# Will this change to a Trainium2 kernel pass its check?

The kernel runs 3 model parts in a row (pe, gru, lumina) on the 8 cores of one Trainium2 chip. It is written with Tile and Bass and kept as a source tree under src/, which a build step joins into one file. The check builds it, runs it in the instruction-level simulator with the race detector on, and compares the outputs with a reference. The source before the change passes.

## The change

~~~diff
--- a/src/lumina/load.py
+++ b/src/lumina/load.py
@@ -4,9 +4,11 @@
     sp = nc.sync
     k = {"cond": stream.load(sp, t["lvrow"][:, :], ins["lumina_cond"][0, :].rearrange("(c p) -> c p", p=128))}
     k["b_mod"] = [stream.load(sp, t["bmod"][32 * n : 32 * n + 1, :], ins["lumina_b_mod"][c.W * n : c.W * n + c.W].partition_broadcast(1)) for n in range(3)]
+    k["w_mod"] = [w_mod(nc, t, ins, stream, m) for m in range(2)]
+    return k
+def w_mod(nc, t, ins, stream, m):
     w = ins["lumina_w_mod"].rearrange("(c p) n -> p c n", p=128)
-    k["w_mod"] = [stream.load(sp, t["w_mod"][:, 4 * m : 4 * m + 4, :], w[:, 4 * m : 4 * m + 4, :]) for m in range(3)]
-    return k
+    return stream.load(nc.sync, t["w_mod"][:, 4 * m : 4 * m + 4, :], w[:, 4 * m : 4 * m + 4, :])
 def projections(nc, t, ins, stream):
     sp = nc.sync
     k = {"lqkv": []}
--- a/src/pe/back.py
+++ b/src/pe/back.py
@@ -1,4 +1,5 @@
 from src.common.sems import Sems, close
+from src.common.warm import warm
 from src.lumina import load as l_load
 from src.lumina import mod
 from src.pe import ln_m, load, proj
@@ -8,21 +9,23 @@
     done = {}
     a.used.clear()
     with tc.tile_critical(name="pe_back", done=done):
+        mod.turn_cond(nc, a, t, k, s, stream, tk)
         ln_m.vectors(nc, a, t, k, s, stream, tk)
+        mod.product(nc, a, t, s, stream, tk, range(12))
+        mod.bias(nc, a, t, s, stream, tk)
+        warm(nc, a, t, 8, 6)
         proj.project(nc, a, t, s, "g")
         proj.project(nc, a, t, s, "e")
-        mod.turn_cond(nc, a, t, k, s, stream, tk)
-        mod.product(nc, a, t, s, stream, tk, range(6))
+        warm(nc, a, t, 8, 6)
+        ln_m.fold_mix(nc, a, t, k, s)
         ln_m.transpose(nc, a, t, k, s, "g")
-        ln_m.fold_mix(nc, a, t, k, s)
-        mod.product(nc, a, t, s, stream, tk, range(6, 12))
-        mod.bias(nc, a, t, s, stream, tk)
+        warm(nc, a, t, 5, 6)
         ln_m.transpose(nc, a, t, k, s, "e")
+        mod.silu(nc, a, t, s)
         ln_m.store_vectors(nc, a, t, s)
-        mod.silu(nc, a, t, s)
+        mod.store(nc, a, t, s)
         for own in "ge":
             ln_m.store(nc, a, t, s, nc.scalar, own)
-        mod.store(nc, a, t, s)
         proj.prepare(nc, t, s, stream, tk)
         for n in range(2):
             proj.add(nc, a, t, s, "g", n)
@@ -38,9 +41,9 @@
         ln_m.store(nc, a, t, s, nc.vector, "e")
         for own in "ge":
             ln_m.rstd(nc, t, k, s, own)
+        s.pj.wait(nc.sync, 1)
+        tk["w_down"] = load.down(nc, t, ins, stream, 0) + tk["w_down"]
         s.pj.wait(nc.sync, 3)
         tk |= l_load.projections(nc, t, ins, stream)
-        s.md.wait(nc.sync, 1)
-        tk["w_down"] = load.down(nc, t, ins, stream, 0) + tk["w_down"]
         close(nc, a, s, done, "dve act pe pool", [(s.mv, ["modv", 3])], most=s.h2)
 
--- a/src/pe/front.py
+++ b/src/pe/front.py
@@ -86,6 +86,7 @@
         tk.update(load.first(nc, t, ins, stream))
         nc.scalar.preload_act_table_set("natural_log_exp_and_others")
         tk.update(load.second(nc, t, s, ins, stream, tk))
+        tk.update(l_load.modulation(nc, t, ins, stream))
         for i in range(c.TILES):
             ln_a.rstd(nc, t, k, s, i)
         pe(PE)
@@ -94,8 +95,8 @@
         attention.programs(nc, a, t, k, s, late)
         s.vv.wait(nc.sync, 5)
         s.ro.wait(nc.sync, 12)
+        tk["w_mod"].append(l_load.w_mod(nc, t, ins, stream, 2))
         tk["w_down"] = load.down(nc, t, ins, stream, 1)
-        tk.update(l_load.modulation(nc, t, ins, stream))
         proj.fold_scale(nc, t, s, stream, tk)
         close(nc, a, s, done, "dve act pe pool", [(s.fg, ["flag", "send"])])
     return tk
--- a/src/pe/ln_m.py
+++ b/src/pe/ln_m.py
@@ -29,6 +29,7 @@
         s.fi.up(norm.fold_in(nc, mv(t, "e")))
 def fold_mix(nc, a, t, k, s):
     s.fi.wait(nc.tensor, 1)
+    s.vec.wait(nc.tensor, 1)
     s.fm.up(norm.fold_mix(nc, a.bank(3, 2), k.mix2, mv(t, "e")))
 def fold_out(nc, a, t, s):
     s.fm.wait(nc.vector, 1)
--- a/src/pe/load.py
+++ b/src/pe/load.py
@@ -30,17 +30,17 @@
     for ticket in tk["w"] + tk["cs"] + tk["gb"] + tk["bqk"] + [tk["bv"]]:
         stream.need(nc.sync, ticket)
     k["vec"] = [stream.load(nc.sync, t["vrow"][row : row + n, :], ins[name].rearrange("(c p) -> c p", p=128)) for name, row, n in VECS]
+    w_o, w_up = (ins[n].rearrange("(c p) n -> p c n", p=128) for n in ("pe_w_o", "pe_w_up"))
+    k["w_o"] = [stream.load(nc.sync, t["w_o"][:, 4 * m : 4 * m + 4, :], w_o[:, 4 * m : 4 * m + 4, :]) for m in range(2)]
+    for half in range(2):
+        k["w_up", half] = [stream.load(nc.sync, t[f"w_up{half}"][:, 2 * m : 2 * m + 2, :], w_up[:, 2 * m : 2 * m + 2, 2048 * half : 2048 * half + 2048]) for m in range(4)]
     k["bc"] = [stream.load(nc.sync, t["bc_g"][:, j, :], ins[name][:].partition_broadcast(128)) for j, name in enumerate(BC)]
     k["bc_e"] = []
     for n in range(2):
         for ticket in k["bc"]:
             stream.need(nc.sync, ticket)
         k["bc_e"].append(stream.load(nc.sync, t["bc_e"][64 * n : 64 * n + 64, :, :], t["bc_g"][64 * n : 64 * n + 64, :, 512 * n : 512 * n + 512]))
-    w_o, w_up = (ins[n].rearrange("(c p) n -> p c n", p=128) for n in ("pe_w_o", "pe_w_up"))
-    k["w_o"] = [stream.load(nc.sync, t["w_o"][:, 4 * m : 4 * m + 4, :], w_o[:, 4 * m : 4 * m + 4, :]) for m in range(2)]
     s.hr.wait(nc.sync, c.TILES)
-    for half in range(2):
-        k["w_up", half] = [stream.load(nc.sync, t[f"w_up{half}"][:, 2 * m : 2 * m + 2, :], w_up[:, 2 * m : 2 * m + 2, 2048 * half : 2048 * half + 2048]) for m in range(4)]
     return k
 def down(nc, t, ins, stream, part):
     w = ins["pe_w_down"].rearrange("(c p) n -> p c n", p=128)
--- a/src/schedule.py
+++ b/src/schedule.py
@@ -28,6 +28,7 @@
     nc.vector.memset(t["V"][:, :, 64:128], 1.0)
     k.early(nc)
     k.sums(nc)
+    tc.no_sync_barrier()
     stream = Stream(tc)
     def before_mix():
         tk = front.section(tc, a, t, k, ins, stream)
~~~

## Review

The change moves loads inside the front section and inside the back section, reorders matmuls and adds warm-up work in the back section, and adds a barrier in src/schedule.py. What order of sections does src/schedule.py set, what stands around the line where the barrier is inserted, and where can the memory placement be located?

~~~text
$ cat -n src/schedule.py | sed -n '1,64p'
1	from src.common import exchange, order
2	from src.common.arena import Arena
3	from src.common.consts import Consts
4	from src.common.first import to_first
5	from src.common.sems import Sems
6	from src.common.stream import Stream
7	from src.gru import out as gru_out
8	from src.gru import section as gru_section
9	from src.gru.plan import PLAN as GRU_PLAN
10	from src.lumina import attention_true_max as l_true_max
11	from src.lumina import mod, sections
12	from src.lumina import out as l_out
13	from src.lumina.plan import EARLY as LUMINA_EARLY
14	from src.lumina.plan import PLAN as LUMINA_PLAN
15	from src.pe import attention_true_max, back, front, load, mlp_section
16	from src.pe import out as pe_out
17	from src.pe.plan import PLAN as PE_PLAN
18	def run(tc, ins, outs):
19	    nc = tc.nc
20	    Sems.start()
21	    a = Arena(nc)
22	    k = Consts(tc, a)
23	    t = a.place(PE_PLAN)
24	    a.place(LUMINA_EARLY)
25	    a.place(GRU_PLAN)
26	    a.place(LUMINA_PLAN)
27	    nc.vector.memset(t["ones"][:, :], 1.0)
28	    nc.vector.memset(t["V"][:, :, 64:128], 1.0)
29	    k.early(nc)
30	    k.sums(nc)
31	    stream = Stream(tc)
32	    def before_mix():
33	        tk = front.section(tc, a, t, k, ins, stream)
34	        tc.no_sync_barrier()
35	        pid = nc.sync.partition_id()
36	        load.own_rows(nc, t, ins, pid)
37	        attention_true_max.again(tc, a, t, k)
38	        return tk, pid
39	    tk, pid = exchange.scatter(tc, [(t["recv"][:, :, :], t["send"][:, :, :])], body=before_mix)
40	    back.section(tc, a, t, k, ins, stream, tk)
41	    every = mod.gather(tc, t)
42	    mlp_section.section(tc, a, t, k, ins, stream, tk, every)
43	    tc.no_sync_barrier()
44	    pid_act = nc.scalar.partition_id()
45	    y0, y1 = pe_out.buffers(nc), gru_out.buffer(nc)
46	    to_first(tc, pe_out.sends_g(t, y0[0]), [y0[0][:, :]], "y0")
47	    tc.no_sync_barrier()
48	    exchange.gather(tc, t["hn_all"][:, :, :, :], t["hn_own"][:, :, :], "R p q i -> S p R q i", hold=True,
49	                    body=lambda: gru_section.section(tc, a, t, k, ins, stream, tk, every))
50	    tc.no_sync_barrier()
51	    to_first(tc, pe_out.sends_e(t, y0[1]) + gru_out.sends(t, y1), [y0[1][:, :], y1[:, :]], "y1")
52	    flag = l_true_max.load_flag(nc, t)
53	    def before_heads():
54	        sections.attend(tc, a, t, k, stream, tk)
55	        l_true_max.again(tc, a, t, k, flag)
56	    exchange.scatter(tc, [(t["lrecv"][:, :, :, :], t["lsend"][:, :, :, :])], "R p S n i -> S p R n i", before_heads)
57	    sections.project(tc, a, t, k, stream, tk)
58	    arrived = exchange.gather(tc, t["lh2_all"][:, :, :, :], t["lh2_own"][:, :, :], "R p q i -> S p R q i")
59	    for store in (*pe_out.store(nc, y0, outs[0], pid == 0), nc.sync.dma_start(out=outs[1][:, :], in_=y1[:, :], cond=pid == 0)):
60	        order.behind(tc, store, arrived, "output stores run beside lumina's MLP, not beside its exchanges")
61	    sections.feed_forward(tc, a, t, k, stream, tk)
62	    exchange.scatter(tc, [(t["lpr"][:, u, :], t[f"lps{u}"][:, :]) for u in range(2)], "R (S i) f -> S (R i) f")
63	    l_out.send(tc, t, lambda: sections.finish(tc, a, t, k))
64	    l_out.store(nc, t, outs[2], (pid == 0, pid_act == 0))
~~~

src/schedule.py places PE_PLAN, LUMINA_EARLY, GRU_PLAN and LUMINA_PLAN. src/pe/back.py is one of the changed files. What is its order before the change?

~~~text
$ cat -n src/pe/back.py | sed -n '1,45p'
1	from src.common.sems import Sems, close
2	from src.lumina import load as l_load
3	from src.lumina import mod
4	from src.pe import ln_m, load, proj
5	def section(tc, a, t, k, ins, stream, tk):
6	    nc = tc.nc
7	    s = Sems(tc, "pb", own="h2 mv fin", pe="vt ct md mb pj fm tr", act="vec cs", dve="pp px xa st ag fi fo hr", pool="ve rs")
8	    done = {}
9	    a.used.clear()
10	    with tc.tile_critical(name="pe_back", done=done):
11	        ln_m.vectors(nc, a, t, k, s, stream, tk)
12	        proj.project(nc, a, t, s, "g")
13	        proj.project(nc, a, t, s, "e")
14	        mod.turn_cond(nc, a, t, k, s, stream, tk)
15	        mod.product(nc, a, t, s, stream, tk, range(6))
16	        ln_m.transpose(nc, a, t, k, s, "g")
17	        ln_m.fold_mix(nc, a, t, k, s)
18	        mod.product(nc, a, t, s, stream, tk, range(6, 12))
19	        mod.bias(nc, a, t, s, stream, tk)
20	        ln_m.transpose(nc, a, t, k, s, "e")
21	        ln_m.store_vectors(nc, a, t, s)
22	        mod.silu(nc, a, t, s)
23	        for own in "ge":
24	            ln_m.store(nc, a, t, s, nc.scalar, own)
25	        mod.store(nc, a, t, s)
26	        proj.prepare(nc, t, s, stream, tk)
27	        for n in range(2):
28	            proj.add(nc, a, t, s, "g", n)
29	            ln_m.stats(nc, t, s, "g", n)
30	        ln_m.aggregate(nc, t, s, "g")
31	        proj.add(nc, a, t, s, "e")
32	        ln_m.stats(nc, t, s, "e")
33	        ln_m.aggregate(nc, t, s, "e")
34	        ln_m.normalize(nc, t, s, "g")
35	        ln_m.fold_out(nc, a, t, s)
36	        ln_m.store(nc, a, t, s, nc.vector, "g")
37	        ln_m.normalize(nc, t, s, "e")
38	        ln_m.store(nc, a, t, s, nc.vector, "e")
39	        for own in "ge":
40	            ln_m.rstd(nc, t, k, s, own)
41	        s.pj.wait(nc.sync, 3)
42	        tk |= l_load.projections(nc, t, ins, stream)
43	        s.md.wait(nc.sync, 1)
44	        tk["w_down"] = load.down(nc, t, ins, stream, 0) + tk["w_down"]
45	        close(nc, a, s, done, "dve act pe pool", [(s.mv, ["modv", 3])], most=s.h2)
~~~

src/pe/back.py runs vectors, both projections, then turn_cond and product in one critical section; the waits for pj at 3 and md at 1 on nc.sync stand in it directly. What banks, signals and waits do turn_cond, product, bias and silu in src/lumina/mod.py use?

~~~text
$ cat -n src/lumina/mod.py | sed -n '1,44p'
1	from concourse import mybir
2	from src.common import exchange
3	from src.common.arena import F32
4	from src.lumina import config as c
5	AF = mybir.ActivationFunctionType
6	ALU = mybir.AluOpType
7	def turn_cond(nc, a, t, k, s, stream, tk):
8	    stream.need(nc.tensor, tk["cond"])
9	    s.ct.up(nc.tensor.transpose(a.bank_bf(6, 12), t["lvrow"][:, :], k.ident[0:12, 0:12]))
10	def product(nc, a, t, s, stream, tk, chunks):
11	    s.cs.wait(nc.tensor, 1)
12	    for ch in chunks:
13	        stream.need(nc.tensor, tk["w_mod"][ch // 4])
14	        for n in range(3):
15	            last = nc.tensor.matmul(a.bank(7, c.W, rows=slice(32 * n, 32 * n + 1)), lhsT=t["condb"][:, ch : ch + 1], rhs=t["w_mod"][:, ch, c.W * n : c.W * n + c.W], start=ch == 0, stop=False)
16	    if ch == c.K - 1:
17	        s.md.up(last)
18	def silu(nc, a, t, s):
19	    s.ct.wait(nc.scalar, 1)
20	    s.cs.up(nc.scalar.activation(t["condb"][:, :], a.bank_bf(6, 12), AF.Silu))
21	def bias(nc, a, t, s, stream, tk):
22	    for n in range(3):
23	        row = slice(32 * n, 32 * n + 1)
24	        stream.need(nc.tensor, tk["b_mod"][n])
25	        last = nc.tensor.matmul(a.bank(7, c.W, rows=row), lhsT=t["ones"][row, 0:1], rhs=t["bmod"][row, :], start=False, stop=True)
26	    s.mb.up(last)
27	def store(nc, a, t, s):
28	    s.mb.wait(nc.scalar, 1)
29	    for n in range(3):
30	        row = slice(32 * n, 32 * n + 1)
31	        s.mv.up(nc.scalar.copy(t["modv"][row, :], a.bank(7, c.W, rows=row)))
32	def gather(tc, t):
33	    every = tc.nc.dram_tensor("mod_all", [8, 3, c.W], F32)
34	    exchange.gather(tc, every[:, :, :], t["modv"][0:65:32, :], "R p f -> S R p f")
35	    return every[:, :, :]
36	def columns(nc, a, t, k, s, stream, ticket):
37	    stream.need(nc.tensor, ticket)
38	    s.mt.up(nc.tensor.transpose(a.bank(0, 72), t["modrow"][:, :], k.ident32[0:72, 0:72]))
39	def store_columns(nc, a, t, s):
40	    s.mt.wait(nc.vector, 1)
41	    ps = a.bank(0, 72)
42	    nc.vector.tensor_copy(t["modT"][:, :], ps)
43	    nc.vector.tensor_copy(t["modb"][:, :], ps)
44	    s.mc.up(nc.vector.tensor_scalar(t["scaleT"][:, :], ps, 1.0, None, ALU.add))
~~~

src/lumina/mod.py shows product waiting on cs from silu on nc.scalar, silu waiting on ct, product and bias accumulating in bank 7 from rows 0, 32 and 64, and turn_cond writing bank 6. Which engines and waits do vectors, transpose, fold_mix, store_vectors and store in src/pe/ln_m.py use, and what banks?

~~~text
$ cat -n src/pe/ln_m.py | sed -n '1,80p'
1	from concourse import mybir
2	from src.common import norm
3	from src.pe import config as c
4	from src.pe.proj import OWN, bc
5	AF = mybir.ActivationFunctionType
6	ALU = mybir.AluOpType
7	SLOT = {"g": 10, "e": 11}
8	def vectors(nc, a, t, k, s, stream, tk):
9	    for ticket in tk["vec"]:
10	        stream.need(nc.tensor, ticket)
11	    s.vt.up(nc.tensor.transpose(a.bank_bf(3, 48, at=64), t["vrow"][:, :], k.ident[0:48, 0:48]))
12	def store_vectors(nc, a, t, s):
13	    s.vt.wait(nc.scalar, 1)
14	    s.vec.up(nc.scalar.copy(t["vec"][:, :], a.bank_bf(3, 48, at=64)))
15	def mv(t, own):
16	    return t["mv"][0 : OWN[own], SLOT[own], :]
17	def rs(t, own):
18	    return t["rs"][0 : OWN[own], SLOT[own] : SLOT[own] + 1]
19	def stats(nc, t, s, own, n=0):
20	    s.xa.wait(nc.vector, n + 1 if own == "g" else 3)
21	    raw = t["raw"][0 : OWN[own], SLOT[own] - 10, 6 * n : 6 * n + 6]
22	    s.st.up(nc.vector.bn_stats(out=raw, in_=t["xb_" + own][:, 512 * n : 512 * n + 512]))
23	def aggregate(nc, t, s, own):
24	    parts = 2 if own == "g" else 1
25	    s.st.wait(nc.vector, 2 if own == "g" else 3)
26	    s.ag.up(nc.vector.bn_aggr(out=mv(t, own), in_=t["raw"][0 : OWN[own], SLOT[own] - 10, 0 : 6 * parts]))
27	    if own == "e":
28	        s.ag.wait(nc.vector, 2)
29	        s.fi.up(norm.fold_in(nc, mv(t, "e")))
30	def fold_mix(nc, a, t, k, s):
31	    s.fi.wait(nc.tensor, 1)
32	    s.fm.up(norm.fold_mix(nc, a.bank(3, 2), k.mix2, mv(t, "e")))
33	def fold_out(nc, a, t, s):
34	    s.fm.wait(nc.vector, 1)
35	    s.fo.up(nc.vector.tensor_copy(mv(t, "e"), a.bank(3, 2)))
36	    s.fo.wait(nc.vector, 1)
37	    s.fo.up(norm.fold_out(nc, mv(t, "e")))
38	def rstd(nc, t, k, s, own):
39	    if own == "g":
40	        s.ag.wait(nc.gpsimd, 1)
41	    else:
42	        s.fo.wait(nc.gpsimd, 2)
43	    s.rs.up(norm.rstd(nc, mv(t, own)[:, 1:2], rs(t, own), k.mhalf[0 : OWN[own], 0:1], c.EPS, s.ve, 1.0 if own == "g" else -1.0))
44	def normalize(nc, t, s, own):
45	    s.rs.wait(nc.vector, 1 if own == "g" else 2)
46	    s.hr.up(norm.normalize(nc, t["h2_" + own][:, :], t["xb_" + own][:, :], mv(t, own)[:, 0:1], rs(t, own)))
47	def transpose(nc, a, t, k, s, own):
48	    h = t["h2_" + own]
49	    if own == "g":
50	        s.hr.wait(nc.tensor, 1)
51	        for ch in range(c.K):
52	            ps = a.bank_bf(4 + ch // 5, 96, at=128 * (ch % 5))
53	            last = nc.tensor.transpose(ps, h[:, 128 * ch : 128 * ch + 128], k.ident[0:96, 0:96])
54	            if ch in (4, 7):
55	                s.tr.up(last)
56	    else:
57	        s.hr.wait(nc.tensor, 2)
58	        s.fo.wait(nc.tensor, 1)
59	        for j in range(4):
60	            last = nc.tensor.transpose(a.bank_bf(3 - j // 2, 128, at=128 * (j % 2)), h[:, 128 * j : 128 * j + 128], k.ident)
61	            if j % 2:
62	                s.tr.up(last)
63	def scale(nc, t, s, eng, ch, out, ps):
64	    g, b = t["vec"][:, ch : ch + 1], t["vec"][:, 8 + ch : 9 + ch]
65	    if eng is nc.scalar:
66	        s.h2.up(eng.activation(out, ps, AF.Identity, bias=b, scale=g))
67	    else:
68	        s.h2.up(eng.tensor_scalar(out, ps, g, b, ALU.mult, ALU.add))
69	def store(nc, a, t, s, eng, own):
70	    on_act = eng is nc.scalar
71	    s.vec.wait(eng, 1)
72	    if own == "g":
73	        s.tr.wait(eng, 2 if on_act else 1)
74	        for ch in range(5, 8) if on_act else range(5):
75	            scale(nc, t, s, eng, ch, t["h2T"][:, ch, 0:96], a.bank_bf(4 + ch // 5, 96, at=128 * (ch % 5)))
76	    else:
77	        s.tr.wait(eng, 4 if on_act else 3)
78	        for j in range(2, 4) if on_act else range(2):
79	            for f in range(2):
80	                scale(nc, t, s, eng, 4 * f + j, t["h2T"][:, 4 * f + j, 96:160], a.bank_bf(3 - j // 2, 64, at=128 * (j % 2) + 64 * f))
~~~

src/pe/ln_m.py shows fold_mix waiting on fi and writing bank 3, vectors also in bank 3, transpose in banks 2 to 5, and store on both engines waiting on vec. Which banks do the two projections use, and what signals does src/pe/proj.py raise and wait for?

~~~text
$ cat -n src/pe/proj.py | sed -n '1,38p'
1	from concourse import mybir
2	from src.pe import config as c
3	ALU = mybir.AluOpType
4	OWN = {"g": 96, "e": 128}
5	def bc(t, own, j):
6	    return t["bc_" + own][0 : OWN[own], j, :]
7	def fold_scale(nc, t, s, stream, tk):
8	    s.ro.wait(nc.gpsimd, 12)
9	    stream.need(nc.gpsimd, tk["bc"][0])
10	    for ch in range(c.K):
11	        stream.need(nc.gpsimd, tk["w_o"][ch // 4])
12	        s.wo.up(nc.gpsimd.tensor_tensor(out=t["w_o"][:, ch, :], in0=t["w_o"][:, ch, :], in1=t["bc_g"][:, 0, :], op=ALU.mult))
13	def prepare(nc, t, s, stream, tk):
14	    v = nc.vector
15	    for ticket in tk["bc"] + tk["bc_e"]:
16	        stream.need(v, ticket)
17	    for i, own in enumerate("ge"):
18	        tmp, xb = t["bb_" + own][:, :], t["xb_" + own][:, :]
19	        s.pp.up(v.tensor_tensor(out=tmp, in0=bc(t, own, 0), in1=bc(t, own, 1), op=ALU.mult))
20	        s.pp.wait(v, i + 1)
21	        s.px.up(v.tensor_tensor(out=xb, in0=t["xo_" + own][:, :], in1=tmp, op=ALU.add))
22	def project(nc, a, t, s, own):
23	    if own == "g":
24	        for n in range(2):
25	            for ch in range(8):
26	                last = nc.tensor.matmul(a.bank(n, rows=slice(0, 96)), lhsT=t["recv"][:, ch, 0 : c.G], rhs=t["w_o"][:, ch, 512 * n : 512 * n + 512], start=ch == 0, stop=ch == 7)
27	            s.pj.up(last)
28	    else:
29	        for ch in range(8):
30	            for n in range(2):
31	                last = nc.tensor.matmul(a.bank(2, rows=slice(64 * n, 64 * n + 64)), lhsT=t["recv"][:, ch, c.G :], rhs=t["w_o"][:, ch, 512 * n : 512 * n + 512], start=ch == 0, stop=ch == 7)
32	        s.pj.up(last)
33	def add(nc, a, t, s, own, n=0):
34	    s.pj.wait(nc.vector, n + 1 if own == "g" else 3)
35	    s.px.wait(nc.vector, 1 if own == "g" else 2)
36	    rows, cols = slice(0, OWN[own]), slice(512 * n, 512 * n + 512)
37	    xb = t["xb_" + own][:, cols]
38	    s.xa.up(nc.vector.tensor_tensor(out=xb, in0=a.bank(n if own == "g" else 2, rows=rows), in1=xb, op=ALU.add))
~~~

src/pe/proj.py shows projections in banks 0 to 2 reading recv and w_o with pj raised three times. In src/common/, what does warm contain, line by line, so that its bank can be checked?

~~~text
$ grep -rnE . src/common/warm.py
1:def warm(nc, a, t, n, bank=7, times=4):
2:    ones = t["ones"][:, :].unsqueeze(1).broadcast_to([128, times, 128])
3:    for _ in range(n):
4:        nc.tensor.matmul(a.bank(bank, 128 * times).rearrange("p (n c) -> p n c", n=times), lhsT=t["ones"][:, :], rhs=ones, start=True, stop=True)
~~~

src/common/warm.py shows warm writing the given bank with start and stop set. Where does src/pe/plan.py place w_down, w_o, w_up0, w_up1, vrow, bc_g and recv, and what shares their bytes?

~~~text
$ cat -n src/pe/plan.py | sed -n '1,63p'
1	from src.common.arena import BF, F32, I32
2	PLAN = {
3	    "x": ("A", 0, (128, 10, 1024), BF),
4	    "hT": ("A", 20480, (128, 8, 1280), BF),
5	    "wraw": ("A", 40960, (128, 3, 8, 128), BF),
6	    "wqkv": ("A", 47104, (128, 3, 8, 128), BF),
7	    "hrow0": ("A", 53248, (128, 1024), BF),
8	    "hrow1": ("A", 55296, (128, 1024), BF),
9	    "hrow2": ("D", 30720, (128, 1024), BF),
10	    "qk0": ("A", 57344, (128, 2, 1280), BF),
11	    "csrow": ("A", 62464, (128, 2, 10, 32), BF),
12	    "w_down": ("A", 0, (128, 32, 1024), BF),
13	    "w_up0": ("B", 0, (128, 8, 2048), BF),
14	    "w_up1": ("B", 32768, (128, 8, 2048), BF),
15	    "w_o": ("C", 0, (128, 8, 1024), BF),
16	    "csdup": ("D", 19456, (128, 2, 10, 128), BF),
17	    "vec": ("D", 3136, (128, 48), F32),
18	    "gain": ("D", 3328, (128, 8), F32),
19	    "bqk": ("D", 3872, (128, 2), BF),
20	    "gb_a": ("D", 3424, (128, 2, 8), BF),
21	    "mv": ("D", 3456, (128, 16, 2), F32),
22	    "rs": ("D", 3584, (128, 16), F32),
23	    "beff": ("D", 3648, (128, 4), F32),
24	    "raw": ("D", 3680, (128, 2, 12), F32),
25	    "ksm": ("D", 3776, (128, 8), F32),
26	    "fm": ("D", 3808, (128, 8), F32),
27	    "flag": ("D", 3840, (1, 1), I32),
28	    "fmx": ("D", 2912, (128, 2, 3), F32),
29	    "cosT": ("D", 4096, (128, 1280), BF),
30	    "sinT": ("D", 6656, (128, 1280), BF),
31	    "QA": ("D", 9216, (128, 1280), BF),
32	    "QB": ("D", 11776, (128, 1280), BF),
33	    "KA": ("D", 28160, (128, 1280), BF),
34	    "KB": ("D", 61440, (128, 1280), BF),
35	    "V": ("D", 14336, (128, 10, 192), BF),
36	    "bvrow": ("D", 18176, (1, 128), BF),
37	    "bvraw": ("D", 18432, (1, 128), BF),
38	    "sq0": ("D", 25600, (128, 512), BF),
39	    "sq1": ("D", 26624, (128, 512), BF),
40	    "rope_tmp": ("D", 32768, (128, 2, 512), BF),
41	    "PT": ("D", 19456, (128, 3, 1024), BF),
42	    "nmx": ("D", 27648, (128, 10, 2), BF),
43	    "rc": ("D", 30720, (128, 2, 256), F32),
44	    "cl": ("D", 32768, (128, 2, 256), F32),
45	    "send": ("D", 34816, (128, 8, 160), BF),
46	    "recv": ("D", 37376, (128, 8, 160), BF),
47	    "xo_g": ("D", 39936, (96, 1024), BF),
48	    "xo_e": ("D", 41984, (128, 512), BF),
49	    "bc_g": ("D", 43008, (128, 4, 1024), BF),
50	    "bc_e": ("D", 51200, (128, 4, 512), BF),
51	    "xb_g": ("D", 55296, (96, 1024), F32),
52	    "xb_e": ("D", 59392, (128, 512), F32),
53	    "h2T": ("D", 61440, (128, 8, 160), BF),
54	    "ones": ("D", 64000, (128, 128), BF),
55	    "vrow": ("D", 64256, (48, 128), BF),
56	    "hid": ("D", 4096, (128, 32, 160), BF),
57	    "bb_g": ("D", 19456, (96, 1024), F32),
58	    "bb_e": ("D", 23552, (128, 512), F32),
59	    "h2_g": ("D", 25600, (96, 1024), BF),
60	    "h2_e": ("D", 27648, (128, 512), BF),
61	    "y_g": ("D", 28672, (96, 1024), BF),
62	    "y_e": ("D", 30720, (128, 512), BF),
63	}
~~~

src/pe/plan.py puts w_down at A 0 to 65536, over x, hT, wraw, wqkv, hrow0, hrow1, qk0 and csrow; w_up0 and w_up1 fill B and w_o sits at C 0 to 16384. Where does src/lumina/plan.py put w_mod, lvrow, condb, bmod and modv, and what else lies on those bytes?

~~~text
$ cat -n src/lumina/plan.py | sed -n '1,72p'
1	from src.common.arena import BF, F32, I32
2	EARLY = {
3	    "w_mod": ("A", 0, (128, 12, 1152), BF),
4	    "modv": ("D", 14336, (65, 384), F32),
5	    "bmod": ("D", 64512, (65, 384), BF),
6	    "lvrow": ("D", 18688, (12, 128), BF),
7	    "condb": ("D", 18944, (128, 12), BF),
8	    "lwraw": ("C", 0, (128, 12, 576), BF),
9	    "lgrow": ("C", 13824, (3, 128), BF),
10	    "lcs": ("C", 14080, (128, 2, 2, 32), BF),
11	    "lcsdup": ("C", 14336, (128, 2, 2, 128), BF),
12	    "modrow": ("C", 15360, (72, 128), F32),
13	    "cosL": ("C", 15872, (128, 256), BF),
14	    "sinL": ("D", 18944, (128, 256), BF),
15	    "modT": ("D", 15104, (128, 72), F32),
16	    "scaleT": ("D", 15392, (128, 72), F32),
17	    "modb": ("D", 15680, (128, 72), BF),
18	    "lbias": ("D", 3904, (128, 16), F32),
19	    "lgv": ("D", 3968, (128, 4), F32),
20	    "lraw": ("D", 4000, (128, 12), F32),
21	    "lmv": ("D", 4064, (128, 4), F32),
22	    "lbv": ("D", 64512, (1, 192), BF),
23	    "lgp": ("D", 64256, (1, 128), BF),
24	    "lgs": ("D", 3008, (1, 4), BF),
25	    "lsb": ("D", 2944, (128, 4), F32),
26	    "lflag": ("D", 2976, (1, 1), I32),
27	    "lwqkv": ("D", 31744, (128, 6, 576), BF),
28	}
29	PLAN = {
30	    "lw_oa": ("A", 0, (128, 8, 1536), BF),
31	    "lw_ob": ("A", 24576, (128, 4, 1536), BF),
32	    "lw_gate": ("A", 36864, (128, 12, 512), BF),
33	    "lw_up": ("A", 49152, (128, 12, 512), BF),
34	    "lw_down": ("C", 0, (128, 4, 1536), BF),
35	    "mod2": ("D", 4096, (128, 384), F32),
36	    "mod3": ("D", 5632, (128, 384), F32),
37	    "mod4": ("D", 7168, (128, 384), F32),
38	    "mod5": ("D", 8704, (128, 384), F32),
39	    "lt32": ("D", 10240, (128, 384), F32),
40	    "lxm": ("D", 11776, (128, 384), F32),
41	    "lh1": ("D", 13312, (128, 384), BF),
42	    "hn_own": ("B", 0, (128, 6, 32), BF),
43	    "hn_all": ("C", 12288, (128, 8, 6, 32), BF),
44	    "hn2": ("B", 3456, (128, 6, 256), BF),
45	    "lqg": ("B", 6528, (128, 3, 256), BF),
46	    "lsq": ("B", 8064, (128, 3, 256), BF),
47	    "lq0": ("B", 9600, (128, 3, 256), BF),
48	    "lrs": ("B", 11136, (128, 3, 256), BF),
49	    "ltmp": ("B", 12672, (128, 3, 256), BF),
50	    "lrope": ("B", 14208, (128, 3, 256), BF),
51	    "lk2": ("B", 15744, (64, 256), BF),
52	    "lV": ("B", 16256, (128, 2, 320), BF),
53	    "lP": ("B", 17536, (128, 3, 2, 256), BF),
54	    "lln": ("B", 59392, (128, 768), F32),
55	    "lnmx": ("B", 20640, (128, 4), BF),
56	    "lnmT": ("B", 20672, (128, 256), BF),
57	    "lrc": ("B", 21696, (128, 3, 256), F32),
58	    "lsend": ("B", 24768, (128, 8, 2, 32), BF),
59	    "lrecv": ("B", 25792, (128, 8, 2, 32), BF),
60	    "lrb": ("B", 26816, (128, 4, 32), BF),
61	    "lmodh": ("B", 27648, (128, 384), F32),
62	    "lh2": ("B", 29184, (128, 384), BF),
63	    "lh2_own": ("B", 29952, (128, 12, 32), BF),
64	    "lh2_all": ("B", 30720, (128, 8, 12, 32), BF),
65	    "lsg": ("B", 36864, (128, 4, 256), F32),
66	    "lhid": ("B", 40960, (128, 4, 256), BF),
67	    "lps0": ("B", 43008, (128, 1536), BF),
68	    "lps1": ("B", 46080, (128, 1536), BF),
69	    "lpr": ("B", 49152, (128, 2, 1536), BF),
70	    "lout": ("B", 55296, (128, 2, 1536), BF),
71	    "ly": ("B", 64512, (128, 384), BF),
72	}
~~~

src/lumina/plan.py puts w_mod at A 0 to 27648, over x at A 0 to 20480 and the start of hT; its thirds of 9216 bytes end at 9216, 18432 and 27648, so the first two lie over x tiles 0 to 8. In the diff, src/pe/front.py waits for vv 5 and ro 12 on nc.sync before the w_down load, which also order the third w_mod part in the new placement. What do load.first, load.second, down and own_rows in src/pe/load.py load, where does the hr wait stand, and what does w_down part 0 cover?

~~~text
$ cat -n src/pe/load.py | sed -n '1,47p'
1	from concourse import bass
2	from src.common import rope
3	from src.pe import config as c
4	VECS = (("pe_g_m", 0, 8), ("pe_b_m", 8, 8), ("pe_b_up", 16, 32))
5	BC = ("pe_ls_a", "pe_b_o", "pe_ls_m", "pe_b_down")
6	def first(nc, t, ins, stream):
7	    k = {"w": [], "cs": []}
8	    sp, pool = nc.sync, nc.gpsimd
9	    x = ins["pe_x"].rearrange("(n p) d -> p n d", p=128)
10	    weights = {0: (1, "pe_w_k"), 1: (0, "pe_w_q"), 2: (2, "pe_w_v")}
11	    for i in range(c.TILES):
12	        k["x", i] = stream.load(sp, t["x"][:, i, :], x[:, i, :])
13	        if i in weights:
14	            m, name = weights[i]
15	            k["w"].append(stream.load(sp, t["wraw"][:, m, :, :], ins[name].rearrange("(p j) n -> p j n", j=8)))
16	        if i in (3, 4):
17	            k["cs"] += rope.load(stream, sp, ins[("pe_cos", "pe_sin")[i - 3]], t["csrow"], i - 3, ((0, 4), (512, 4), (1024, 2)))
18	    k["gb"] = [stream.load(pool, t["gb_a"][:, j, :], ins[name].rearrange("(p j) -> p j", j=8)) for j, name in enumerate(("pe_g_a", "pe_b_a"))]
19	    k["bqk"] = [stream.load(pool, t["bqk"][:, j : j + 1], ins[name].rearrange("(p o) -> p o", o=1)) for j, name in enumerate(("pe_b_q", "pe_b_k"))]
20	    k["bv"] = stream.load(pool, t["bvraw"][:, :], ins["pe_b_v"][:].partition_broadcast(1))
21	    return k
22	def own_rows(nc, t, ins, pid):
23	    g = ins["pe_x"][c.FIRST :, :].rearrange("(t s) d -> t s d", t=c.STEPS)
24	    for s in range(c.STEPS):
25	        nc.sync.dma_start(out=t["xo_g"][16 * s : 16 * s + 16, :], in_=g[s, bass.ds(pid * 16, 16), :])
26	    for n in range(2):
27	        nc.sync.dma_start(out=t["xo_e"][64 * n : 64 * n + 64, :], in_=ins["pe_x"][bass.ds(pid * 64, 64), 512 * n : 512 * n + 512])
28	def second(nc, t, s, ins, stream, tk):
29	    k = {}
30	    for ticket in tk["w"] + tk["cs"] + tk["gb"] + tk["bqk"] + [tk["bv"]]:
31	        stream.need(nc.sync, ticket)
32	    k["vec"] = [stream.load(nc.sync, t["vrow"][row : row + n, :], ins[name].rearrange("(c p) -> c p", p=128)) for name, row, n in VECS]
33	    k["bc"] = [stream.load(nc.sync, t["bc_g"][:, j, :], ins[name][:].partition_broadcast(128)) for j, name in enumerate(BC)]
34	    k["bc_e"] = []
35	    for n in range(2):
36	        for ticket in k["bc"]:
37	            stream.need(nc.sync, ticket)
38	        k["bc_e"].append(stream.load(nc.sync, t["bc_e"][64 * n : 64 * n + 64, :, :], t["bc_g"][64 * n : 64 * n + 64, :, 512 * n : 512 * n + 512]))
39	    w_o, w_up = (ins[n].rearrange("(c p) n -> p c n", p=128) for n in ("pe_w_o", "pe_w_up"))
40	    k["w_o"] = [stream.load(nc.sync, t["w_o"][:, 4 * m : 4 * m + 4, :], w_o[:, 4 * m : 4 * m + 4, :]) for m in range(2)]
41	    s.hr.wait(nc.sync, c.TILES)
42	    for half in range(2):
43	        k["w_up", half] = [stream.load(nc.sync, t[f"w_up{half}"][:, 2 * m : 2 * m + 2, :], w_up[:, 2 * m : 2 * m + 2, 2048 * half : 2048 * half + 2048]) for m in range(4)]
44	    return k
45	def down(nc, t, ins, stream, part):
46	    w = ins["pe_w_down"].rearrange("(c p) n -> p c n", p=128)
47	    return [stream.load(nc.sync, t["w_down"][:, 4 * m : 4 * m + 4, :], w[:, 4 * m : 4 * m + 4, :]) for m in range(4 * part, 4 * part + 4)]
~~~

src/pe/load.py shows w_down part 0 at chunks 0 to 15, which is A 0 to 32768, hence over all of w_mod, and hr waited for with c.TILES before the moved w_mod load. The first two thirds of w_mod now follow the hr wait in load.second and cover x tiles 0 to 8. Which instructions in src/pe/ln_a.py read x, and which one raises hr, per tile?

~~~text
$ cat -n src/pe/ln_a.py | sed -n '1,65p'
1	from concourse import mybir
2	from src.common import norm
3	from src.pe import config as c
4	AF = mybir.ActivationFunctionType
5	ALU = mybir.AluOpType
6	def gain(nc, t, s, stream, tk):
7	    stream.need(nc.vector, tk["gb"][0])
8	    s.vec.up(nc.vector.tensor_copy(t["gain"][:, :], t["gb_a"][:, 0, :]))
9	def biases(nc, a, t, s, stream, tk):
10	    pe = nc.tensor
11	    for ticket in [tk["gb"][1]] + tk["w"] + [tk["bv"]]:
12	        stream.need(pe, ticket)
13	    s.ht.wait(pe, 2)
14	    b_a = t["gb_a"][:, 1, :]
15	    for m in range(2):
16	        for ch in range(c.K):
17	            pe.matmul(a.bank(1, 1, at=m), lhsT=t["wraw"][:, m, ch, :], rhs=b_a[:, ch : ch + 1], start=ch == 0, stop=ch == c.K - 1)
18	    row = a.bank(1, 128, rows=slice(0, 1), at=64)
19	    for ch in range(c.K):
20	        pe.matmul(row, lhsT=b_a[:, ch : ch + 1], rhs=t["wraw"][:, 2, ch, :], start=ch == 0, stop=False)
21	    s.bm.up(pe.matmul(row, lhsT=t["ones"][0:1, 0:1], rhs=t["bvraw"][:, :], start=False, stop=True))
22	def store_biases(nc, a, t, s, stream, tk):
23	    for ticket in tk["bqk"]:
24	        stream.need(nc.scalar, ticket)
25	    s.bm.wait(nc.scalar, 1)
26	    for m in range(2):
27	        s.be.up(nc.scalar.activation(t["beff"][:, m : m + 1], a.bank(1, 1, at=m), AF.Identity, bias=t["bqk"][:, m : m + 1]))
28	    s.be.up(nc.scalar.copy(t["bvrow"][:, :], a.bank(1, 128, rows=slice(0, 1), at=64)))
29	def scale_weights(nc, t, s, stream, tk, eng, chunks):
30	    s.vec.wait(eng, 1)
31	    for ticket in tk["w"]:
32	        stream.need(eng, ticket)
33	    for ch in chunks:
34	        out, w, g = t["wqkv"][:, :, ch, :], t["wraw"][:, :, ch, :], t["gain"][:, ch : ch + 1]
35	        if eng is nc.scalar:
36	            s.ws.up(eng.activation(out, w, AF.Copy, scale=g))
37	        else:
38	            s.ws.up(eng.tensor_scalar(out, w, g, None, ALU.mult))
39	def stats(nc, t, s, stream, tk, i):
40	    stream.need(nc.vector, tk["x", i])
41	    raw = t["raw"][:, i % 2, :]
42	    for j in range(2):
43	        s.st.up(nc.vector.bn_stats(out=raw[:, 6 * j : 6 * j + 6], in_=t["x"][:, i, 512 * j : 512 * j + 512]))
44	def aggregate(nc, t, s, i):
45	    s.st.wait(nc.vector, 2 * i + 2)
46	    s.ag.up(nc.vector.bn_aggr(out=t["mv"][:, i, :], in_=t["raw"][:, i % 2, :]))
47	def rstd(nc, t, k, s, i):
48	    s.ag.wait(nc.gpsimd, i + 1)
49	    s.rs.up(norm.rstd(nc, t["mv"][:, i, 1:2], t["rs"][:, i : i + 1], k.mhalf[:, 0:1], c.EPS, s.ve))
50	def normalize(nc, t, s, i):
51	    s.rs.wait(nc.vector, i + 1)
52	    s.tr.wait(nc.vector, i - 2)
53	    s.hr.up(norm.normalize(nc, t[f"hrow{i % 3}"][:, :], t["x"][:, i, :], t["mv"][:, i, 0:1], t["rs"][:, i : i + 1]))
54	def transpose(nc, a, t, k, s, i):
55	    s.hr.wait(nc.tensor, i + 1)
56	    s.ht.wait(nc.tensor, i - 1)
57	    s.be.wait(nc.tensor, 3 if i == 3 else 0)
58	    ps, h = a.bank_bf(i % 2), t[f"hrow{i % 3}"]
59	    for ch in range(c.K):
60	        last = nc.tensor.transpose(ps[:, 128 * ch : 128 * ch + 128], h[:, ch :: c.K], k.ident)
61	    s.tr.up(last)
62	def evacuate(nc, a, t, s, i):
63	    s.tr.wait(nc.scalar, i + 1)
64	    ps = a.bank_bf(i % 2).rearrange("p (c r) -> p c r", c=c.K)
65	    s.ht.up(nc.scalar.copy(t["hT"][:, :, 128 * i : 128 * i + 128], ps))
~~~

src/pe/ln_a.py shows x read by bn_stats and normalize on nc.vector, with hr raised by normalize, so hr at 10 follows the last read of x there. Open hazards: w_down over w_mod after pj 1, w_up before hr, bank 6 in warm. bias issues three one-row matmuls at partitions 0, 32 and 64 into bank 7, raises mb on the third, and store now follows mb sooner on nc.scalar. Which docs lines state how row tiles order and complete?

~~~text
$ grep -rnE '[Rr]ow tile|row-tile|row group|out of order.*PE|PE.*(complete|finish)[a-z]* in order' docs/trainium-docs/engines
(library or docs, not printed)
~~~

The search pointed to docs/trainium-docs/engines/01-tensor-engine.md, lines 433 and 455: row tiles in one bank and quadrant collide when unordered, and small-K matmuls in distinct row groups run concurrently. Do the neighbouring lines say whether a later matmul's signal covers an earlier one in another row tile, as mb does for bias?

~~~text
$ cat -n docs/trainium-docs/engines/01-tensor-engine.md | sed -n '418,462p'
(library or docs, not printed)
~~~

Lines 427 and 458 of 01-tensor-engine.md say of tiled matmuls that they complete in program order; with that, mb covers all three bias rows and pj at 1 likely covers the earlier product. src/common/exchange.py and norm.py were not opened. Does the check on the changed kernel pass?

## Verdict

1. lvrow, bmod and w_mod parts 0 and 1 load after hr reaches 10. Those parts fill A 0 to 18432, inside x (20480 bytes); x is read at ln_a.py 43 and 53 on nc.vector, and hr rises with the last. lvrow (D 18688) and bmod (D 64512) meet no live front tile in the plans.
2. w_mod part 2 reaches hT, but stays behind vv 5 and ro 12.
3. w_up loads before hr; the PE plan has nothing else in B, and the lumina tiles there belong to later sections.
4. The largest risk: w_down part 0 (A 0 to 32768) overwrites w_mod after pj 1 instead of md 1. product now precedes project on nc.tensor, and matmuls complete in program order, so pj 1 covers it.
5. Warm-up in bank 6 follows product, whose cs wait covers silu's read. Bank 7 is complete before mb, again by program order.
6. turn_cond, silu, product has no cycle. fold_mix waits for vec, behind silu and vt, so bank 3 is read first; fi precedes hr on nc.vector.
7. Open, weighed as small: exchange.py and attention_true_max.py were not read.

Forecast: passes.

## The check

~~~text
tile_stack_pe_gru_lumina.py: 49 modules, 2176 lines
Relative error of output 0 in the simulator: 3.133e-03
Relative error of output 1 in the simulator: 4.561e-03
Relative error of output 2 in the simulator: 5.010e-03
1 passed
~~~

## What the pass rests on

The check passed with output errors of 3.133e-03, 4.561e-03 and 5.010e-03, which does not show why. The pj wait at 1 on nc.sync in src/pe/back.py is what replaced the md wait before w_down overwrites w_mod. Which lines of the libraries define the race error and the conflicting-read message, so that the forecast can separate the two?

~~~text
$ grep -rnE 'RaceCondition|potentially conflicting|race_detect|detect_race' lib/concourse
(library or docs, not printed)
~~~

One line of the changed src/pe/back.py is to be removed. Which pj and w_down lines does that file now hold, each with its exact text?

~~~text
$ grep -rnE 's\.pj\.wait|w_down|product|project\(' src/pe/back.py
14:        mod.product(nc, a, t, s, stream, tk, range(12))
17:        proj.project(nc, a, t, s, "g")
18:        proj.project(nc, a, t, s, "e")
44:        s.pj.wait(nc.sync, 1)
45:        tk["w_down"] = load.down(nc, t, ins, stream, 0) + tk["w_down"]
46:        s.pj.wait(nc.sync, 3)
~~~

src/pe/back.py holds the pj wait at line 44 and the w_down load at 45, and lib/concourse/race_detector.pyi defines RaceCondition and SemaphoreRace at lines 41 and 42. Does that file say when an unordered DMA write against an earlier or later matmul read is reported?

~~~text
$ cat -n lib/concourse/race_detector.pyi | sed -n '56,135p'
(library or docs, not printed)
~~~

The lines read in lib/concourse/race_detector.pyi do not show when an unordered transfer is reported. The wait for pj at 1 in src/pe/back.py line 44 remains the chosen guard. Does the check fail once that line alone is removed, and under which kind of message?

In src/pe/back.py the wait for pj at 1 on nc.sync holds the load of w_down part 0 (A 0 to 32768) until the first half (n = 0) of projection g has finished. In the changed order product precedes project on nc.tensor, so that value also shows that the matmuls over w_mod (A 0 to 27648) are complete. Without it the load likely shares no order with those matmuls inside the critical section, between whose instructions Tile puts no waits. Nothing then keeps the transfer from overwriting w_mod while product still has to read it, and the race detector should stop the run.

~~~diff
--- a/src/pe/back.py
+++ b/src/pe/back.py
@@ -41,7 +41,6 @@
         ln_m.store(nc, a, t, s, nc.vector, "e")
         for own in "ge":
             ln_m.rstd(nc, t, k, s, own)
-        s.pj.wait(nc.sync, 1)
         tk["w_down"] = load.down(nc, t, ins, stream, 0) + tk["w_down"]
         s.pj.wait(nc.sync, 3)
         tk |= l_load.projections(nc, t, ins, stream)
~~~

Data race: the run likely stops with a RaceCondition between the w_down load on nc.sync and a product matmul reading w_mod on nc.tensor. The conflicting-read check naming w_mod is the less likely outcome.

~~~text
tile_stack_pe_gru_lumina.py: 49 modules, 2175 lines
E   concourse.bass_interp.WorkerRaceCondition: Worker process crashed during simulation: 1 (exit code 1), 2 (exit code 1), 3 (exit code 1), 4 (exit code 1), 5 (exit code 1), 6 (exit code 1), 7 (exit code 1), 8 (exit code 1)
E   Worker 1 raised bass_rust.RaceCondition: Single-core race (core 0)
E   WRITE(timed_kernel/w_down_115) without proper synchronization with prior op READ(timed_kernel/w_mod_166) which is PE instruction #516, but this WRITE is only synchronized with PE instructions through #513. The current op is SDMA packets on HWDGE queue of SP (qSPDynamicHW) engines 0,1,2,3,4,5,6,7,8,9,10,11,12,13,14,15 (#57 on engine 0).
E   Prior Instruction I-1885 :  PE Matmult wait:S[load_SP_6]>=64 out=[dt.float32@banks67_set+512:[[1024, 1], [1, 384]]] in=[dt.bfloat16@timed_kernel/w_mod_166_set:[[13824, 128], [1, 384]], dt.bfloat16@timed_kernel/condb_170_set:[[12, 128], [1, 1]]] start_tensor_calc=True stop_tensor_calc=False tile_size=(128, 32) tile_position=(0, 0)  layer=timed_kernel
E   Current Instruction I-2079 :  SP DMACopy wait:S[pf_fin]>=4 out=[dt.bfloat16@timed_kernel/w_down_115_set:[[32768, 128], [1024, 4], [1, 1024]]] in=[dt.bfloat16@pe_w_down_set:[[1024, 128], [131072, 4], [1, 1024]]] queue=qSPDynamicHW mode=Copy oob_is_err=True cce_op=AluOpType.bypass single_packet=False ant_dge_precooked=True  update:S[load_SP_1]+=16 layer=timed_kernel
E   Prior READ AP: PhysicalAccessPattern(ap=[[13824, 128], [1, 384]], offset=0, dtype=dt.bfloat16, dynamic_ap_info=None, memref='timed_kernel/w_mod_166', memsetref='timed_kernel/w_mod_166_set', shape_register=None, bass_ap=None)
E   Current WRITE AP: PhysicalAccessPattern(ap=[[32768, 128], [1024, 4], [1, 1024]], offset=0, dtype=dt.bfloat16, dynamic_ap_info=None, memref='timed_kernel/w_down_115', memsetref='timed_kernel/w_down_115_set', shape_register=None, bass_ap=None)
E   Shadow view of prior READ:694
E   Shadow view of current WRITE:761
E   Prior Instruction Traceback:
E     File "test_sim_stack_pe_gru_lumina.py", line 1161, in test_tile_stack_pe_gru_lumina
E       _rtest()
E     File "test_sim_stack_pe_gru_lumina.py", line 867, in test_tile_stack_pe_gru_lumina
E       _ret = tile_stack_pe_gru_lumina_kernel(tc, ins, outs)
E     File "src/main.py:8, in tile_stack_pe_gru_lumina_kernel
E       schedule__run(tc, ins, outs)
E     File "src/schedule.py:41, in schedule__run
E       pe_back__section(tc, a, t, k, ins, stream, tk)
E     File "src/pe/back.py:14, in pe_back__section
E       lumina_mod__product(nc, a, t, s, stream, tk, range(12))
E     File "src/lumina/mod.py:15, in lumina_mod__product
E       last = nc.tensor.matmul(a.bank(7, lumina_config__W, rows=slice(32 * n, 32 * n + 1)), lhsT=t["condb"][:, ch : ch + 1], rhs=t["w_mod"][:, ch, lumina_config__W * n : lumina_config__W * n + lumina_config__W], start=ch == 0, stop=False)
E   Current Instruction Traceback:
E     File "test_sim_stack_pe_gru_lumina.py", line 1161, in test_tile_stack_pe_gru_lumina
E       _rtest()
E     File "test_sim_stack_pe_gru_lumina.py", line 867, in test_tile_stack_pe_gru_lumina
E       _ret = tile_stack_pe_gru_lumina_kernel(tc, ins, outs)
E     File "src/main.py:8, in tile_stack_pe_gru_lumina_kernel
E       schedule__run(tc, ins, outs)
E     File "src/schedule.py:41, in schedule__run
E       pe_back__section(tc, a, t, k, ins, stream, tk)
E     File "src/pe/back.py:44, in pe_back__section
E       tk["w_down"] = pe_load__down(nc, t, ins, stream, 0) + tk["w_down"]
E     File "src/pe/load.py:47, in pe_load__down
E       return [stream.load(nc.sync, t["w_down"][:, 4 * m : 4 * m + 4, :], w[:, 4 * m : 4 * m + 4, :]) for m in range(4 * part, 4 * part + 4)]
E     File "src/common/stream.py:15, in load
E       queue.dma_start(out=out, in_=in_).then_inc(sem, 16)
E   caused by RuntimeError: in instruction I-2079: OpDebugInfo(OpDebugInfoData { op_name: None, tensorizer_id: None, filename: Some("tile_stack_pe_gru_lumina.py"), lineno: Some(209), bass_funcname: Some("common_stream__Stream.load"), kernel_name: Some("test_tile_stack_pe_gru_lumina:timed_kernel"), 
E   (The other workers' errors are in this exception's `raised`, and on stderr.)
1 failed
~~~

## Why

In src/pe/back.py the load of w_down part 0 on nc.sync (A 0 to 32768) overwrites w_mod (A 0 to 27648). The change waits there for pj at 1 instead of md at 1 and puts product ahead of project on nc.tensor, so pj first rises after the last product matmul in that engine's order. With that wait alone removed, the run stopped with a RaceCondition: the write to w_down was not synchronized with a product matmul's read of w_mod. The runs do not isolate the other moves, the warm-up or the added barrier.

In these versions the overwrite of w_mod held where nc.sync, before the load, waited for an nc.tensor signal raised at or after the last product matmul (md before the change, pj after it), and failed without that wait.

Read before the verdict: src/schedule.py:1-64, src/pe/back.py:1-45, src/lumina/mod.py:1-44, src/pe/ln_m.py:1-80, src/pe/proj.py:1-38, src/pe/plan.py:1-63, src/lumina/plan.py:1-72, src/pe/load.py:1-47, src/pe/ln_a.py:1-65, docs/trainium-docs/engines/01-tensor-engine.md:418-462.
